# Will this change to a Trainium2 kernel pass its check?

The kernel runs 3 model parts in a row (sana, mpt1b, qwenmoe) on the 8 cores of one Trainium2 chip. It is written with Tile and Bass and kept as a source tree under src/, which a build step joins into one file. The check builds it, runs it in the instruction-level simulator with the race detector on, and compares the outputs with a reference. The source before the change passes.

## The change

~~~diff
--- a/src/mpt1b/order.py
+++ b/src/mpt1b/order.py
@@ -19,6 +19,8 @@
             ln_in.turn(k, i + 1)
         qkv.values(k, i)
         qkv.turn(k, i)
+        if i == 0:
+            ln_mid.put_means(k)
         if i:
             attend.mix(k, i - 1)
     ln_mid.scale_weight(k, 2)
--- a/src/sana/order.py
+++ b/src/sana/order.py
@@ -71,7 +71,7 @@
     mix.attend(k, 3)
     mix.turn(k, 3)
     ln_mid.put_means(k)
-    alibi.make(k)
+    next_mid.share_means(k)
 def mlp(k):
     acts.use(k, acts.GELU)
     pe.warm(k, 26, 4)
@@ -100,12 +100,11 @@
     pe.warm(k, 8, 4)
     up.step(k, 3)
     up.turn(k, 3)
-    next_mid.share_means(k)
+    alibi.make(k)
     acts.use(k, acts.LOG_EXP)
     pe.warm(k, 24, 4)
     down.step(k, 0)
     pe.warm(k, 10, 4)
     for t in range(1, 4):
         down.step(k, t)
-    next_mid.put_means(k)
 
~~~

## Review

The change moves three calls: share_means of next_mid and alibi.make swap places in src/sana/order.py, and put_means of the MPT layer moves from the end of the Sana order to step 0 of src/mpt1b/order.py. Where are put_means, share_means, next_mid and alibi defined and called?

~~~text
$ grep -rnE 'put_means|share_means|next_mid|ln_mid|alibi' src
src/mpt1b/ln_mid.py:8:def share_means(k):
src/mpt1b/ln_mid.py:10:    ln_cols.share_means(k, NORM, "m.wo")
src/mpt1b/ln_mid.py:11:def put_means(k):
src/mpt1b/ln_mid.py:12:    ln_cols.put_means(k, NORM, "m.wo")
src/mpt1b/alibi.py:16:    nc.vector.tensor_scalar(b["m.neg"][:], b["m.slope"][:], -1.0, None, ALU.mult).then_inc(k.sem("alibi"), 1)
src/mpt1b/alibi.py:17:    nc.vector.wait_ge(k.sem("alibi"), 1)
src/mpt1b/alibi.py:20:        nc.vector.scalar_tensor_tensor(b["m.alibi"][:, h, :], gap, b["m.neg"][:, h : h + 1], mask, ALU.mult, ALU.add).then_inc(k.sem("alibi"), 1)
src/mpt1b/order.py:2:from src.mpt1b import attend, ln_in, ln_mid, out, qkv
src/mpt1b/order.py:17:            ln_mid.scale_weight(k, i - 1)
src/mpt1b/order.py:24:    ln_mid.scale_weight(k, 2)
src/mpt1b/order.py:26:    ln_mid.scale_weight(k, 3)
src/mpt1b/order.py:31:    ln_mid.turn(k, 0)
src/mpt1b/order.py:32:    ln_mid.share(k, 0)
src/mpt1b/order.py:35:    ln_mid.turn(k, 1)
src/mpt1b/order.py:36:    ln_mid.share(k, 1)
src/mpt1b/plan.py:16:    "m.alibi": ("keep", 13120, (P, 2, 384), F32),
src/mpt1b/up.py:5:from src.mpt1b.ln_mid import NORM
src/mpt1b/attend.py:16:        nc.vector.wait_ge(k.sem("alibi"), 3)
src/mpt1b/attend.py:19:        s, p, bias = b["m.s"][:, h, 0:width], b["m.p"][:, h, 0:width], b["m.alibi"][:, h, 384 - width : 384]
src/mpt1b/out.py:4:from src.mpt1b import ln_mid
src/mpt1b/out.py:10:        nc.tensor.wait_ge(k.sem("mid_m"), ln_mid.NORM.means + 5)
src/mpt1b/out.py:16:    ln_cols.center(k, ln_mid.NORM, i, n, acc, b["m.res"][:, i, :], b["mlnmv"][:, i, 0:1], b["m.x1"][:, i, :], b["m.zs"])
src/sana/ln_mid.py:10:def share_means(k):
src/sana/ln_mid.py:14:    ln_cols.share_means(k, NORM, "sana.wo", "bo")
src/sana/ln_mid.py:15:def put_means(k):
src/sana/ln_mid.py:17:    ln_cols.put_means(k, NORM, "sana.wo")
src/sana/order.py:2:from src.mpt1b import alibi
src/sana/order.py:3:from src.mpt1b import ln_mid as next_mid
src/sana/order.py:4:from src.sana import dense, down, ln_in, ln_mid, mix, out, plan, project, state, up
src/sana/order.py:32:    ln_mid.clear(k)
src/sana/order.py:47:            ln_mid.share_means(k)
src/sana/order.py:51:            alibi.load(k, t - 2)
src/sana/order.py:73:    ln_mid.put_means(k)
src/sana/order.py:74:    alibi.make(k)
src/sana/order.py:80:    ln_mid.turn(k, 0)
src/sana/order.py:83:    ln_mid.turn(k, 1)
src/sana/order.py:86:    ln_mid.turn(k, 2)
src/sana/order.py:88:    ln_mid.turn(k, 3)
src/sana/order.py:90:    ln_mid.root(k, 0)
src/sana/order.py:92:    ln_mid.root(k, 1)
(57 lines in all)
~~~

The definitions lie in src/mpt1b/ln_mid.py, src/mpt1b/alibi.py and a shared ln_cols module. What is the order of the Sana layer around alibi.make?

~~~text
$ cat -n src/sana/order.py | sed -n '1,80p'
1	from src.common import acts, consts, exchange, pe, stream
2	from src.mpt1b import alibi
3	from src.mpt1b import ln_mid as next_mid
4	from src.sana import dense, down, ln_in, ln_mid, mix, out, plan, project, state, up
5	def load(k, loads):
6	    exchange.open_doors(k)
7	    consts.fill(k)
8	    plan.clear_chunks(k)
9	    ln_in.load(k, 0, k.nc.scalar)
10	    consts.load_tables(k)
11	    consts.load_vectors(k, 0, k.nc.scalar)
12	    k.core = k.nc.sync.partition_id()
13	    k.head0 = plan.first_column(k.nc.sync, k.core)
14	    k.nc.sync.wait_ge(k.sem("chunks"), 2)
15	    stream.issue(k, loads[0:1])
16	    ln_in.load(k, 1, k.nc.sync)
17	    stream.issue(k, loads[1:2])
18	    k.nc.gpsimd.wait_ge(k.sem("chunks"), 2)
19	    k.nc.gpsimd.wait_ge(stream.filled(k, "sana.wv"), 16 * plan.HEAD_PARTS)
20	    consts.load_vectors(k, 1, k.nc.gpsimd)
21	    dense.load_rows(k)
22	    plan.load_rests(k)
23	    for t in (2, 3):
24	        ln_in.load(k, t, k.nc.sync)
25	    stream.issue(k, loads[2:3])
26	    out.load(k)
27	    out.add_bias(k)
28	    stream.issue(k, loads[3:])
29	def attention(k):
30	    acts.use(k, acts.LOG_EXP)
31	    state.clear(k)
32	    ln_mid.clear(k)
33	    up.clear(k)
34	    ln_in.measure(k, 0)
35	    consts.cast_tables(k)
36	    ln_in.normalize(k, 0)
37	    consts.turn_vectors(k, 0)
38	    ln_in.turn(k, 0)
39	    ln_in.measure(k, 1)
40	    pe.warm(k, 20, 1)
41	    for t in range(4):
42	        project.keys(k, t)
43	        if t < 3:
44	            ln_in.normalize(k, t + 1)
45	            ln_in.turn(k, t + 1)
46	        if t == 2:
47	            ln_mid.share_means(k)
48	        if t < 2:
49	            ln_in.measure(k, t + 2)
50	        else:
51	            alibi.load(k, t - 2)
52	        project.values(k, t)
53	    consts.turn_vectors(k, 1)
54	    up.prepare(k)
55	    k.nc.gpsimd.wait_ge(k.sem("door"), 16)
56	    project.query(k, 0)
57	    state.gather(k)
58	    project.query(k, 1)
59	    project.turn_query(k, 0)
60	    mix.attend(k, 0)
61	    project.query(k, 2)
62	    mix.turn(k, 0)
63	    project.turn_query(k, 1)
64	    mix.attend(k, 1)
65	    project.query(k, 3)
66	    mix.turn(k, 1)
67	    project.turn_query(k, 2)
68	    mix.attend(k, 2)
69	    project.turn_query(k, 3)
70	    mix.turn(k, 2)
71	    mix.attend(k, 3)
72	    mix.turn(k, 3)
73	    ln_mid.put_means(k)
74	    alibi.make(k)
75	def mlp(k):
76	    acts.use(k, acts.GELU)
77	    pe.warm(k, 26, 4)
78	    out.step(k, 0)
79	    out.step(k, 1)
80	    ln_mid.turn(k, 0)
~~~

Which file holds ln_cols and where are its share_means, its put_means and its users?

~~~text
$ grep -rnE 'ln_cols|def share_means|def put_means' src
src/mpt1b/ln_mid.py:1:from src.common import ln_cols
src/mpt1b/ln_mid.py:7:NORM = ln_cols.ColumnNorm("mmid", TILES0, 2, 5, CHUNKS0, COLS, DIM, F_MID, (128, 128))
src/mpt1b/ln_mid.py:8:def share_means(k):
src/mpt1b/ln_mid.py:10:    ln_cols.share_means(k, NORM, "m.wo")
src/mpt1b/ln_mid.py:11:def put_means(k):
src/mpt1b/ln_mid.py:12:    ln_cols.put_means(k, NORM, "m.wo")
src/mpt1b/ln_mid.py:14:    ln_cols.share(k, NORM, i, k.buf["m.x1"][:, i, :])
src/mpt1b/ln_mid.py:16:    ln_cols.root(k, NORM, i)
src/mpt1b/ln_mid.py:19:    ln_cols.turn(k, NORM, i, b["m.zs"], b["m.h2O"][:, i, :])
src/mpt1b/ln_mid.py:23:    ln_cols.scale_weight(k, k.nc.vector, [k.buf[f"m.up{j}"][:, c, :] for c in range(4)], G_M + 4 * j)
src/mpt1b/out.py:1:from src.common import ln_cols
src/mpt1b/out.py:16:    ln_cols.center(k, ln_mid.NORM, i, n, acc, b["m.res"][:, i, :], b["mlnmv"][:, i, 0:1], b["m.x1"][:, i, :], b["m.zs"])
src/sana/ln_mid.py:1:from src.common import ln_cols
src/sana/ln_mid.py:7:NORM = ln_cols.ColumnNorm("mid", 0, 0, 0, 0, COLS, DIM, F_MID, BLOCKS)
src/sana/ln_mid.py:10:def share_means(k):
src/sana/ln_mid.py:14:    ln_cols.share_means(k, NORM, "sana.wo", "bo")
src/sana/ln_mid.py:15:def put_means(k):
src/sana/ln_mid.py:17:    ln_cols.put_means(k, NORM, "sana.wo")
src/sana/ln_mid.py:22:    ln_cols.turn(k, NORM, t, b["zs"], b["h2O"][:, t, :], b["h2R"][0 : BLOCKS[2], t, :])
src/sana/ln_mid.py:25:    ln_cols.root(k, NORM, t)
src/sana/up.py:1:from src.common import ln_cols
src/sana/up.py:28:    ln_cols.scale_weight(k, nc.gpsimd, [w[:, c, :] for c in range(CHUNKS)], G_M)
src/sana/out.py:4:from src.common import ln_cols
src/sana/out.py:29:    ln_cols.center(k, ln_mid.NORM, t, n, acc, x1, b["mid0"][:, t : t + 1], x1, b["zs"])
src/sana/out.py:31:    ln_cols.share(k, ln_mid.NORM, t, k.buf["x1"][:, t, :])
src/common/ln_cols.py:18:def share_means(k, s, weight, rows=None):
src/common/ln_cols.py:26:def put_means(k, s, weight):
~~~

Where does the MPT plan place the tiles?

~~~text
$ cat -n src/mpt1b/plan.py | sed -n '1,80p'
1	from src.common.kit import BF, F32, P
2	from src.common.stream import NARROW, narrow
3	from src.mpt1b.config import CHUNKS, COLS, DIM, DOWN_PARTS, MID, QK, TILES, V
4	from src.sana import config as sana
5	CORE = ("core_a", "core_b", "hbm")
6	SHARDS = {
7	    "mpt1b_w_q": (None, CORE), "mpt1b_w_k": (None, CORE), "mpt1b_w_v": (None, CORE), "mpt1b_w_o": (None, CORE),
8	    "mpt1b_w_up": (None, CORE), "mpt1b_w_down": (CORE, None), "mpt1b_slope": (CORE,),
9	}
10	BUFFERS = {
11	    "m.h": ("a", 0, (P, TILES, CHUNKS, P), BF),
12	    "m.mixT": ("b", 0, (P, TILES, CHUNKS, P), BF),
13	    "m.h2T": ("a", 0, (P, TILES, CHUNKS, P), BF),
14	    "m.res": ("keep", 4832, (P, TILES, COLS), BF),
15	    "m.x1": ("keep", 7072, (P, TILES, COLS), F32),
16	    "m.alibi": ("keep", 13120, (P, 2, 384), F32),
17	    "m.slope": ("keep", 16192, (P, 2), BF),
18	    "m.neg": ("keep", 17472, (P, 2), F32),
19	    "mmidst": ("keep", 16224, (P, TILES, 1, 6), F32),
20	    "mmidgot": ("keep", 16320, (P, TILES, 8, 6), F32),
21	    "mlnst": ("keep", 16896, (P, TILES, 4, 6), F32),
22	    "mlnmv": ("keep", 17184, (P, TILES, 2), F32),
23	    "mlntmp": ("keep", 17216, (P, TILES), F32),
24	    "mlnr": ("keep", 17248, (P, TILES), F32),
25	    "mmidmv": ("keep", 17280, (P, TILES, 2), F32),
26	    "mmidtmp": ("keep", 17312, (P, TILES), F32),
27	    "mmidr": ("keep", 17344, (P, TILES), F32),
28	    "mmidws": ("work", 34976, (P, CHUNKS), F32),
29	    "mmidwm": ("work", 35040, (P, CHUNKS), F32),
30	    "mmidwb": ("work", 35104, (P, CHUNKS), F32),
31	    "mmidwg": ("work", 35168, (P, 8, CHUNKS), F32),
32	    "mmidmean": ("work", 35680, (P, TILES), F32),
33	    "m.max": ("keep", 17376, (P, 6), F32),
34	    "m.sum": ("keep", 17408, (P, 6), F32),
35	    "m.inv": ("keep", 17440, (P, 6), F32),
36	    "m.qkT": ("work", 0, (P, 4, TILES * P), BF),
37	    "m.v": ("work", 3072, (P, TILES, COLS), BF),
38	    "m.s": ("work", 4608, (P, 2, 384), F32),
39	    "m.p": ("work", 7680, (P, 2, 384), BF),
40	    "m.pT": ("work", 9216, (P, 2, 384), BF),
41	    "m.mixO": ("work", 10976, (P, TILES, COLS), BF),
42	    "m.zs": ("work", 14048, (P, 2, COLS), BF),
43	    "m.h2O": ("work", 15200, (P, TILES, COLS), BF),
44	    "m.z": ("work", 24736, (P, 2, DIM), BF),
45	    "m.gap": ("work", 24736, (P, 2, 384), F32),
46	    "m.qk": ("work", 32928, (P, 2, 512), BF),
47	}
48	MLP_BUFFERS = {
49	    "m.part": ("b", 0, (P, TILES, DIM), BF),
50	    "m.got": ("ring", NARROW, (P, 2, 8, COLS), BF),
51	    "m.y1_0": ("a", 0, (P, 8, COLS), BF),
52	    "m.y1_1": ("a", 4096, (P, 8, COLS), BF),
53	    "m.ys": ("work", 12512, (P, TILES, COLS), BF),
54	    "m.hid": ("work", 32928, (P, 2, 512), BF),
55	    "m.hidT": ("work", 16736, (P, TILES, 8, P), BF),
56	    "m.y1_2": ("a", 8192, (P, 8, COLS), BF),
57	}
58	def _chunks(source):
59	    return lambda slot: [(slot[:, :, 0 : source.shape[1]], source.rearrange("(c p) n -> p c n", p=P))]
60	def _pieces(source, n):
61	    width = DIM // n
62	    rows = source.rearrange("(c p) n -> p c n", p=P)
63	    return lambda slot: [(slot[:, :, width * j : width * (j + 1)], rows[:, :, width * j : width * (j + 1)]) for j in range(n)]
64	def loads(k):
65	    i, square, more, w = k.ins, (CHUNKS, COLS), (CHUNKS, COLS + 2), k.ins["mpt1b_w_up"]
66	    places = {"v": (10, None), "q": (0, sana.KV + 6), "k": (1, sana.KV + 7), "o": (11, None)}
67	    first = [(f"m.w{n}", narrow(j), more if n == "o" else square, _chunks(i[f"mpt1b_w_{n}"][:, :]), after) for n, (j, after) in places.items()]
68	    free = (sana.QUERY + 3, sana.OUT + 3, sana.OUT + 3, sana.UP + 3)
69	    up = [(f"m.up{j}", narrow(2 + j), (4, MID), _chunks(w[512 * j : 512 * (j + 1), :]), free[j]) for j in range(4)]
70	    w = i["mpt1b_w_down"]
71	    places = (narrow(6), narrow(7), ("work", 24736), narrow(0))
72	    free = (sana.DOWN + 3, sana.DOWN + 3, V[1], QK[2])
73	    down = [(f"m.down{j}", places[j], (2, DIM), _pieces(w[COLS * j : COLS * (j + 1), :], DOWN_PARTS[j]), free[j]) for j in range(4)]
74	    return first, up, down
~~~

mmidwg lies in work at 35168. The hazards are the shared means buffers and the semaphore order. How do the Sana tiles share these bytes?

~~~text
$ cat -n src/sana/plan.py | sed -n '1,80p'
1	import concourse.bass as bass
2	from src.common.kit import BF, F32, P
3	from src.common.stream import wide
4	from src.sana.config import BROW, CHUNKS, COLS, DIM, HEAD_COLS, ONES, REPEATED, TILES
5	CORE = ("core_a", "core_b", "hbm")
6	SHARDS = {
7	    "sana_w_o": (None, CORE), "sana_b_o": (CORE,),
8	    "sana_w_mup": (None, CORE), "sana_b_mup": (CORE,), "sana_w_mdown": (None, CORE), "sana_b_mdown": (CORE,),
9	}
10	BUFFERS = {
11	    "x": ("c", 0, (P, TILES, DIM), BF),
12	    "h": ("a", 0, (P, TILES, CHUNKS, P), BF),
13	    "mixT": ("b", 0, (P, TILES, CHUNKS, P), BF),
14	    "h2T": ("a", 0, (P, TILES, CHUNKS, P), BF),
15	    "hidT": ("b", 0, (P, TILES, CHUNKS, P), BF),
16	    **{f"y0_{t}": ("c", 4480 * t, (P, 8, COLS), BF) for t in range(TILES)},
17	    "brow": ("keep", 1408, (1, BROW), BF),
18	    "bo": ("keep", 2560, (P, COLS), BF),
19	    "xres": ("keep", 4832, (P, TILES, COLS), BF),
20	    "x1": ("keep", 7072, (P, TILES, COLS), F32),
21	    "lnst": ("keep", 11552, (P, TILES, 5, 6), F32),
22	    "lnmv": ("keep", 12032, (P, TILES, 2), F32),
23	    "lntmp": ("keep", 12064, (P, TILES), F32),
24	    "lnr": ("keep", 12096, (P, TILES), F32),
25	    "midst": ("keep", 12128, (P, TILES, 1, 6), F32),
26	    "midgot": ("keep", 12224, (P, TILES, 8, 6), F32),
27	    "midmv": ("keep", 12992, (P, TILES, 2), F32),
28	    "midtmp": ("keep", 13024, (P, TILES), F32),
29	    "midr": ("keep", 13056, (P, TILES), F32),
30	    "midmean": ("keep", 1024, (P, TILES), F32),
31	    "mid0": ("keep", 1056, (P, TILES), F32),
32	    "bvec": ("work", 30464, (P, COLS), F32),
33	    "ut": ("work", 31584, (P, 2, COLS), F32),
34	    "midwg": ("work", 33824, (P, 8, 19), F32),
35	    "midws": ("work", 34432, (P, 19), F32),
36	    "midwm": ("work", 34528, (P, 19), F32),
37	    "midwb": ("work", 34624, (P, 19), F32),
38	    "bcol": ("work", 35488, (P, CHUNKS), BF),
39	    "kt": ("work", 0, (P, TILES, HEAD_COLS), BF),
40	    "vt": ("work", 2304, (P, TILES, HEAD_COLS), BF),
41	    "qs": ("work", 4608, (P, 2, HEAD_COLS), BF),
42	    "qT": ("work", 5760, (P, 3, TILES * P), BF),
43	    "saug": ("work", 8832, (P, 3, 132), BF),
44	    "den": ("work", 9632, (P, 2, 3, 4), F32),
45	    "rec": ("work", 9728, (P, 2, 3, 4), F32),
46	    "ms": ("work", 9824, (P, 2, HEAD_COLS), BF),
47	    "mixO": ("work", 10976, (P, TILES, 256), BF),
48	    "mixR": ("work", 13024, (32, TILES, P), BF),
49	    "zs": ("work", 14048, (P, 2, HEAD_COLS), BF),
50	    "h2O": ("work", 15200, (P, TILES, 256), BF),
51	    "h2R": ("work", 17248, (32, TILES, P), BF),
52	    "hs": ("work", 18272, (P, 2, HEAD_COLS), BF),
53	    "hidO": ("work", 19424, (P, TILES, 256), BF),
54	    "hidR": ("work", 21472, (32, TILES, P), BF),
55	    "ys": ("work", 22496, (P, TILES, COLS), BF),
56	}
57	def first_column(engine, core):
58	    first = core * HEAD_COLS - ((core + 1) >> 3) * REPEATED
59	    return engine.snap(first.with_bounds(min_val=0, max_val=DIM - HEAD_COLS))
60	def _heads(k, source, bias):
61	    def parts(slot):
62	        cols = bass.ds(k.head0, HEAD_COLS)
63	        rows = source[0:2176, cols].rearrange("(k p) c -> p k c", p=P)
64	        last = [(slot[0:ONES, 17, :], source[2176:DIM, cols]), (slot[ONES : ONES + 1, 17, :], bias[cols].unsqueeze(0))]
65	        return [(slot[:, 0:17, :], rows), *last]
66	    return parts
67	def clear_chunks(k):
68	    v, b = k.nc.vector, k.buf
69	    for name in ("sana.wk", "sana.wv", "sana.wq"):
70	        v.memset(b[name][ONES:P, 17, :], 0.0)
71	    v.memset(b["sana.wo"][0:REPEATED, 14, :], 0.0)
72	    for name in ("sana.wup", "sana.wdown"):
73	        v.memset(b[name][96:P, 17, :], 0.0)
74	    v.memset(b["h"][ONES:P, :, 17, :], 0.0).then_inc(k.sem("chunks"), 1)
75	    v.wait_ge(k.sem("chunks"), 1)
76	    v.memset(b["h"][ONES : ONES + 1, :, 17, :], 1.0).then_inc(k.sem("chunks"), 1)
77	def _by_core(source, rows):
78	    n = DIM // rows
79	    per = source[0 : rows * n].rearrange("(r f) c -> r f c", f=rows)
80	    def parts(slot):
~~~

The order files place share_means earlier, at line 74 of src/sana/order.py, and put_means later, at step 0 of the MPT loop. What do share_means and put_means of ln_cols read, write, wait for and increment, and on which engines?

~~~text
$ cat -n src/common/ln_cols.py | sed -n '1,80p'
1	from dataclasses import dataclass
2	from src.common.consts import EPS
3	from src.common.exchange import arrival, gather_rows
4	from src.common.kit import ALU, AX
5	from src.common.norm import inverse_root_on_pool, stats
6	from src.common.outbox import turn_out
7	@dataclass(frozen=True)
8	class ColumnNorm:
9	    tag: str
10	    tiles: int
11	    sums: int
12	    means: int
13	    gains: int
14	    cols: int
15	    width: int
16	    flips: tuple
17	    blocks: tuple
18	def share_means(k, s, weight, rows=None):
19	    nc, b, sem = k.nc, k.buf, k.sem("mid_w")
20	    sums, chunks = b[s.tag + "ws"], b[weight].shape[1]
21	    nc.vector.tensor_reduce(sums[:, 0:chunks], b[weight][:, :, 0 : s.cols], AX.X, ALU.add).then_inc(sem, 1)
22	    if rows is not None:
23	        nc.vector.tensor_reduce(sums[:, chunks : chunks + 1], b[rows][:], AX.X, ALU.add).then_inc(sem, 1)
24	    nc.gpsimd.wait_ge(sem, s.sums + (1 if rows is None else 2))
25	    gather_rows(k, b[s.tag + "wg"][:], sums[:], arrival(k, s.tag + "w", 0))
26	def put_means(k, s, weight):
27	    nc, b, sem = k.nc, k.buf, k.sem("mid_m")
28	    mean, back, w = b[s.tag + "wm"], b[s.tag + "wb"], b[weight]
29	    chunks = w.shape[1]
30	    high, low = w[:, :, s.cols], w[:, :, s.cols + 1]
31	    nc.vector.wait_ge(arrival(k, s.tag + "w", 0), 16)
32	    nc.vector.tensor_reduce(back[:], b[s.tag + "wg"][:].rearrange("p r c -> p c r"), AX.X, ALU.add).then_inc(sem, 1)
33	    nc.vector.wait_ge(sem, s.means + 1)
34	    nc.vector.tensor_scalar(mean[:], back[:], 1.0 / s.width, None, ALU.mult).then_inc(sem, 1)
35	    nc.vector.wait_ge(sem, s.means + 2)
36	    nc.vector.tensor_copy(high, mean[:, 0:chunks]).then_inc(sem, 1)
37	    nc.vector.wait_ge(sem, s.means + 3)
38	    nc.vector.tensor_copy(back[:, 0:chunks], high).then_inc(sem, 1)
39	    nc.vector.wait_ge(sem, s.means + 4)
40	    nc.vector.tensor_tensor(low, mean[:, 0:chunks], back[:, 0:chunks], op=ALU.subtract).then_inc(sem, 1)
41	def center(k, s, i, n, acc, before, first, x1, z):
42	    nc, b = k.nc, k.buf
43	    mean = b[s.tag + "mean"][:, i : i + 1]
44	    nc.vector.wait_ge(k.full[n % 4], n // 4 + 1)
45	    nc.vector.tensor_reduce(mean, acc[:, s.cols : s.cols + 2], AX.X, ALU.add).then_inc(k.sem("mid_c"), 1)
46	    nc.vector.tensor_tensor(x1, acc[:, 0 : s.cols], before, op=ALU.add).then_inc(k.free[n % 4], 1)
47	    if i >= 2:
48	        m = s.flips[i - 2]
49	        nc.vector.wait_ge(k.full[4 + m % 3], m // 3 + 1)
50	    nc.vector.wait_ge(k.sem("mid_c"), s.tiles + i + 1)
51	    nc.vector.wait_ge(k.free[n % 4], n // 4 + 1)
52	    nc.vector.tensor_scalar(z[:, i % 2, 0 : s.cols], x1, mean, first, ALU.subtract, ALU.subtract).then_inc(k.sem("mid_z"), 1)
53	def share(k, s, i, x1):
54	    nc, b, sem = k.nc, k.buf, k.sem("mid_s")
55	    stats(nc, b[s.tag + "st"][:, i], x1, s.cols).then_inc(sem, 1)
56	    nc.gpsimd.wait_ge(sem, s.tiles + i + 1)
57	    gather_rows(k, b[s.tag + "got"][:, i], b[s.tag + "st"][:, i, 0, :], arrival(k, s.tag, i))
58	def turn(k, s, i, z, main, rest=None):
59	    nc, m = k.nc, s.flips[i]
60	    nc.tensor.wait_ge(k.sem("mid_z"), s.tiles + i + 1)
61	    bank = turn_out(k, m, z[:, i % 2, :], s.blocks)
62	    nc.scalar.wait_ge(k.full[4 + m % 3], m // 3 + 1)
63	    last = nc.scalar.copy(main, bank[:, 0:256])
64	    if rest is not None:
65	        last = nc.scalar.copy(rest, bank[0 : s.blocks[2], 256:384])
66	    last.then_inc(k.free[4 + m % 3], 1)
67	    nc.gpsimd.wait_ge(k.free[4 + m % 3], m // 3 + 1)
68	def root(k, s, i):
69	    nc, b, v = k.nc, k.buf, k.sem("mid_v")
70	    mv, square = b[s.tag + "mv"], b[s.tag + "tmp"][:, i : i + 1]
71	    nc.vector.wait_ge(arrival(k, s.tag, i), 16)
72	    nc.vector.bn_aggr(mv[:, i, :], b[s.tag + "got"][:, i].rearrange("p r s -> p (r s)")).then_inc(v, 1)
73	    nc.vector.wait_ge(v, 2 * (s.tiles + i) + 1)
74	    nc.vector.tensor_scalar(square, mv[:, i, 1:2], EPS[0], None, ALU.add).then_inc(v, 1)
75	    nc.gpsimd.wait_ge(v, 2 * (s.tiles + i) + 2)
76	    inverse_root_on_pool(k, b[s.tag + "r"][:, i : i + 1], square).then_inc(k.sem("mid_p"), 1)
77	def scale_weight(k, engine, chunks, gain):
78	    for j, w in enumerate(chunks):
79	        g = k.buf["cols"][:, gain + j : gain + j + 1]
80	        engine.tensor_scalar(w, w, g, None, ALU.mult).then_inc(k.sem("mid_g"), 1)
~~~

NORM in src/mpt1b/ln_mid.py is built with TILES0, 2, 5 and CHUNKS0. Which waits stand there?

~~~text
$ cat -n src/mpt1b/ln_mid.py | sed -n '1,30p'
1	from src.common import ln_cols
2	from src.common.exchange import arrival, gather_rows
3	from src.common.stream import filled
4	from src.mpt1b.config import COLS, DIM, F_MID, G_M
5	from src.sana.config import CHUNKS as CHUNKS0
6	from src.sana.config import TILES as TILES0
7	NORM = ln_cols.ColumnNorm("mmid", TILES0, 2, 5, CHUNKS0, COLS, DIM, F_MID, (128, 128))
8	def share_means(k):
9	    k.nc.vector.wait_ge(filled(k, "m.wo"), 16)
10	    ln_cols.share_means(k, NORM, "m.wo")
11	def put_means(k):
12	    ln_cols.put_means(k, NORM, "m.wo")
13	def share(k, i):
14	    ln_cols.share(k, NORM, i, k.buf["m.x1"][:, i, :])
15	def root(k, i):
16	    ln_cols.root(k, NORM, i)
17	def turn(k, i):
18	    b = k.buf
19	    ln_cols.turn(k, NORM, i, b["m.zs"], b["m.h2O"][:, i, :])
20	    gather_rows(k, b["m.h2T"][:, i].rearrange("p (r g) f -> p r (g f)", g=2), b["m.h2O"][:, i, :], arrival(k, "mh2", i))
21	def scale_weight(k, j):
22	    k.nc.vector.wait_ge(filled(k, f"m.up{j}"), 16)
23	    ln_cols.scale_weight(k, k.nc.vector, [k.buf[f"m.up{j}"][:, c, :] for c in range(4)], G_M + 4 * j)
~~~

share_means in src/mpt1b/ln_mid.py waits for the fill of m.wo on the vector engine. The load of m.wo has slot narrow(11) and no free condition in src/mpt1b/plan.py, after the loads of v, q and k, and q and k wait on sana.KV + 6 and + 7. On which queue and in what order does the stream issue loads and what do its waits mean?

~~~text
$ cat -n src/common/stream.py | sed -n '1,80p'
1	from src.common.arena import start_of
2	from src.common.kit import BF, P
3	WIDE, NARROW = 10_368, 8_192
4	TAIL = 12 * NARROW + 64
5	def wide(j):
6	    return ("ring", WIDE * j)
7	def narrow(j):
8	    return ("ring", NARROW * j)
9	def place_loads(k, loads):
10	    for name, (region, offset), shape, _, _ in loads:
11	        k.buf[name] = k.nc.alloc_sbuf_tensor_at(name, [P, *shape], BF, offset=start_of(region) + offset)
12	def filled(k, name):
13	    return k.sem(f"filled.{name}")
14	def issue(k, loads):
15	    sp = k.nc.sync
16	    for name, _, _, parts, after in loads:
17	        if after is not None:
18	            sp.wait_ge(k.full[after % 4], after // 4 + 1)
19	        for slot_part, source in parts(k.buf[name]):
20	            sp.dma_start(out=slot_part, in_=source).then_inc(filled(k, name), 16)
~~~

stream.issue waits on the sync engine for full counts and then starts the loads in list order. The lines show mmidwg in work from 35168 over 8 x 16 x 4 = 512 bytes if CHUNKS is 16, and bcol at work 35488; gather_rows writes mmidwg from all cores, now at the end of attention. Which lines read or write bcol, and what are the CHUNKS values?

~~~text
$ grep -rnE '\[f?"(bcol|bvec|ut|brow)"\]|bcol|^ *(CHUNKS|COLS|DIM|TILES|KV|QUERY|OUT|UP|DOWN|TURN[A-Z_]*|F_[A-Z]+|HEAD_COLS|V|QK|ATTEND)\b.*=' src
src/mpt1b/config.py:1:TILES = 3
src/mpt1b/config.py:2:DIM = 2048
src/mpt1b/config.py:3:CHUNKS = 16
src/mpt1b/config.py:4:COLS = 256
src/mpt1b/config.py:8:QK, V, SCORE, ATTEND, OUT = (28, 30, 36), (29, 33, 39), (31, 37, 42), (34, 40, 45), (44, 47, 48)
src/mpt1b/config.py:9:UP = ((49, 50), (55, 56), (64, 65))
src/mpt1b/config.py:10:DOWN = ((51, 52, 53, 54), (61, 66, 67, 70), (71, 72, 73, 74))
src/mpt1b/config.py:13:TURN, REDUCE, SIDE_END = 4, 7, 11
src/qwenmoe/config.py:2:DIM = 2048
src/qwenmoe/config.py:3:CHUNKS = 16
src/qwenmoe/config.py:4:COLS = 256
src/sana/config.py:1:TILES = 4
src/sana/config.py:2:DIM = 2240
src/sana/config.py:3:CHUNKS = 18
src/sana/config.py:6:COLS = 280
src/sana/config.py:10:KV, QUERY, MIX, OUT, UP, DOWN, ACC_END = 0, 8, 12, 16, 20, 24, 28
src/sana/plan.py:38:    "bcol": ("work", 35488, (P, CHUNKS), BF),
src/sana/dense.py:15:        pairs.append((b["ones"][0:1, :], b["brow"][0:1, bias : bias + COLS]))
src/sana/dense.py:20:    row, at = k.buf["brow"], 0
src/sana/up.py:16:    nc.vector.tensor_copy(b["bcol"][:], b["cols"][:, B_M : B_M + CHUNKS]).then_inc(k.sem("bcol"), 1)
src/sana/up.py:17:    nc.tensor.wait_ge(k.sem("bcol"), 1)
src/sana/up.py:22:    pairs = [(b["bcol"][:, c : c + 1].to_broadcast([P, P]), w[:, c, :]) for c in range(CHUNKS)]
src/sana/up.py:23:    pairs.append((b["ones"][0:1, :], b["brow"][0:1, B_UP : B_UP + COLS]))
src/sana/up.py:26:    nc.scalar.copy(b["bvec"][:], k.bank[SIDE][:, 0:COLS]).then_inc(k.free[SIDE], 1)
src/sana/up.py:35:    ut = b["ut"][:, t % 2, :]
src/sana/up.py:40:    nc.vector.scalar_tensor_tensor(ut, acc, b["midr"][:, t : t + 1], b["bvec"][:], ALU.mult, ALU.add).then_inc(k.free[n % 4], 1)
~~~

With 64 bytes per sender, row 5 of mmidwg spans 35488 to 35552, which holds the bcol bytes. The lines of src/sana/order.py put state.gather, mix.attend and up.prepare before the moved share. What does up.prepare read, write and wait for on the vector and pool engines?

~~~text
$ cat -n src/sana/up.py | sed -n '1,80p'
1	from src.common import ln_cols
2	from src.common.arena import SIDE
3	from src.common.exchange import arrival
4	from src.common.kit import ACT, ALU, P
5	from src.common.outbox import post, turn_out
6	from src.common.pe import chain
7	from src.common.stream import filled
8	from src.sana.config import B_M, B_UP, BIAS, BLOCKS, BROW_PARTS, CHUNKS, COLS, F_UP, G_M, UP
9	from src.sana.dense import product
10	from src.sana.plan import COL_PARTS, COL_RESTS
11	def clear(k):
12	    k.nc.vector.memset(k.buf["hidR"][:], 0.0)
13	def prepare(k):
14	    nc, b, w = k.nc, k.buf, k.buf["sana.wup"]
15	    nc.vector.wait_ge(k.free[SIDE], BIAS)
16	    nc.vector.tensor_copy(b["bcol"][:], b["cols"][:, B_M : B_M + CHUNKS]).then_inc(k.sem("bcol"), 1)
17	    nc.tensor.wait_ge(k.sem("bcol"), 1)
18	    nc.tensor.wait_ge(filled(k, "sana.wup"), 16 * COL_PARTS)
19	    nc.tensor.wait_ge(k.sem("rest.sana.wup"), 16 * COL_RESTS)
20	    nc.tensor.wait_ge(k.sem("brow"), 16 * BROW_PARTS)
21	    nc.tensor.wait_ge(k.free[SIDE], BIAS)
22	    pairs = [(b["bcol"][:, c : c + 1].to_broadcast([P, P]), w[:, c, :]) for c in range(CHUNKS)]
23	    pairs.append((b["ones"][0:1, :], b["brow"][0:1, B_UP : B_UP + COLS]))
24	    chain(nc, k.bank[SIDE][:, 0:COLS], pairs).then_inc(k.full[SIDE], 1)
25	    nc.scalar.wait_ge(k.full[SIDE], BIAS + 1)
26	    nc.scalar.copy(b["bvec"][:], k.bank[SIDE][:, 0:COLS]).then_inc(k.free[SIDE], 1)
27	    nc.gpsimd.wait_ge(k.full[SIDE], BIAS + 1)
28	    ln_cols.scale_weight(k, nc.gpsimd, [w[:, c, :] for c in range(CHUNKS)], G_M)
29	def step(k, t):
30	    nc, b, n = k.nc, k.buf, UP + t
31	    if t == 0:
32	        nc.tensor.wait_ge(k.sem("mid_g"), CHUNKS)
33	    nc.tensor.wait_ge(arrival(k, "h2", t), 32)
34	    acc = product(k, n, t, "h2T", "sana.wup", COL_PARTS)
35	    ut = b["ut"][:, t % 2, :]
36	    nc.vector.wait_ge(k.sem("mid_p"), t + 1)
37	    if t >= 2:
38	        nc.vector.wait_ge(k.sem("up_h"), t - 1)
39	    nc.vector.wait_ge(k.full[n % 4], n // 4 + 1)
40	    nc.vector.scalar_tensor_tensor(ut, acc, b["midr"][:, t : t + 1], b["bvec"][:], ALU.mult, ALU.add).then_inc(k.free[n % 4], 1)
41	    if t >= 2:
42	        m = F_UP[t - 2]
43	        nc.scalar.wait_ge(k.full[4 + m % 3], m // 3 + 1)
44	    nc.scalar.wait_ge(k.free[n % 4], n // 4 + 1)
45	    nc.scalar.activation(b["hs"][:, t % 2, 0:COLS], ut, ACT.Gelu_apprx_tanh).then_inc(k.sem("up_h"), 1)
46	def turn(k, t):
47	    nc, b = k.nc, k.buf
48	    m = F_UP[t]
49	    nc.tensor.wait_ge(k.sem("up_h"), t + 1)
50	    bank = turn_out(k, m, b["hs"][:, t % 2, :], BLOCKS)
51	    nc.vector.wait_ge(k.full[4 + m % 3], m // 3 + 1)
52	    nc.vector.tensor_copy(b["hidO"][:, t, :], bank[:, 0:256])
53	    nc.vector.tensor_copy(b["hidR"][0:24, t, :], bank[0:24, 256:384]).then_inc(k.free[4 + m % 3], 1)
54	    nc.gpsimd.wait_ge(k.free[4 + m % 3], m // 3 + 1)
55	    post(k, b["hidT"], b["hidO"], b["hidR"], "hid", t)
~~~

up.prepare makes the tensor engine read bcol and the pool wait for full[SIDE] at BIAS + 1 (lines 17 to 28 of src/sana/up.py), before state.gather in src/sana/order.py. share_means of the MPT layer now follows mix.attend and mix.turn. Which waits of src/sana/mix.py tie the vector and pool engines to other cores?

~~~text
$ cat -n src/sana/mix.py | sed -n '1,60p'
1	from src.common.arena import SIDE
2	from src.common.kit import ALU, P
3	from src.common.outbox import post, turn_out
4	from src.sana.config import F_MIX, F_QUERY, GROUPS, MIX, STATE
5	def attend(k, t):
6	    nc, b, v = k.nc, k.buf, k.sem("mix_v")
7	    n, m = MIX + t, F_QUERY[t]
8	    if t == 0:
9	        nc.tensor.wait_ge(k.free[SIDE], STATE + 1)
10	    nc.tensor.wait_ge(k.free[4 + m % 3], m // 3 + 1)
11	    nc.tensor.wait_ge(k.free[n % 4], n // 4)
12	    acc = k.bank[n % 4]
13	    for g, w in GROUPS:
14	        last = nc.tensor.matmul(acc[:, 132 * g : 132 * g + 132], b["qT"][0:w, g, P * t : P * (t + 1)], b["saug"][0:w, g, :], start=True, stop=True)
15	    last.then_inc(k.full[n % 4], 1)
16	    den, rec, ms = b["den"][:, t % 2], b["rec"][:, t % 2], b["ms"][:, t % 2, :]
17	    parts = acc[:, 0:396].rearrange("p (g c) -> p g c", g=3)
18	    nc.vector.wait_ge(k.full[n % 4], n // 4 + 1)
19	    nc.vector.tensor_scalar(den, parts[:, :, 128:132], 1e-6, None, ALU.add).then_inc(v, 1)
20	    nc.vector.wait_ge(v, 2 * t + 1)
21	    nc.vector.reciprocal(rec, den).then_inc(v, 1)
22	    nc.vector.wait_ge(v, 2 * t + 2)
23	    if t >= 2:
24	        m = F_MIX[t - 2]
25	        nc.vector.wait_ge(k.full[4 + m % 3], m // 3 + 1)
26	    num = parts[:, 0:2, 0:128].rearrange("p g (h f) -> p g h f", f=32)
27	    nc.vector.tensor_tensor(ms[:, 0:256].rearrange("p (g h f) -> p g h f", g=2, f=32), num, rec[:, 0:2, :].unsqueeze(3).to_broadcast([P, 2, 4, 32]), op=ALU.mult)
28	    nc.vector.tensor_scalar(ms[:, 256:288], acc[:, 264:296], rec[:, 2, 0:1], None, ALU.mult).then_inc(k.free[n % 4], 1)
29	def turn(k, t):
30	    nc, b = k.nc, k.buf
31	    n, m = MIX + t, F_MIX[t]
32	    nc.tensor.wait_ge(k.free[n % 4], n // 4 + 1)
33	    bank = turn_out(k, m, b["ms"][:, t % 2, :], (128, 128, 32))
34	    nc.scalar.wait_ge(k.full[4 + m % 3], m // 3 + 1)
35	    nc.scalar.copy(b["mixO"][:, t, :], bank[:, 0:256])
36	    nc.scalar.copy(b["mixR"][:, t, :], bank[0:32, 256:384]).then_inc(k.free[4 + m % 3], 1)
37	    nc.gpsimd.wait_ge(k.free[4 + m % 3], m // 3 + 1)
38	    post(k, b["mixT"], b["mixO"], b["mixR"], "mix", t)
~~~

src/sana/order.py showed the local order of the pool. Which cross-core waits (arrival and door) stand in src, and which of them lie between the bcol read and the moved share?

~~~text
$ grep -rnE 'wait_ge\((arrival|k\.sem\("door|k\.sem\("sent)|return_credit|"sent"|"door"' src
src/mpt1b/down.py:2:from src.common.exchange import arrival, gather_rows, return_credit, scatter_columns
src/mpt1b/down.py:47:    nc.tensor.wait_ge(arrival(k, "mpart", piece), 16)
src/mpt1b/down.py:55:        return_credit(k, "m.credit")
src/mpt1b/ln_in.py:13:    k.nc.sync.wait_ge(arrival(k, "y0", i), 16)
src/mpt1b/ln_in.py:16:    k.nc.vector.wait_ge(arrival(k, "y0", i), 16)
src/mpt1b/up.py:9:        nc.tensor.wait_ge(arrival(k, "mh2", i), 16)
src/mpt1b/up.py:32:    engine.wait_ge(arrival(k, "mh2", 0), 16)
src/mpt1b/out.py:11:    nc.tensor.wait_ge(arrival(k, "mmix", i), 16)
src/qwenmoe/rows.py:17:    engine.wait_ge(arrival(k, "qpart", 0), 16)
src/qwenmoe/rows.py:20:    nc.tensor.wait_ge(arrival(k, "qx", 0), 16)
src/qwenmoe/rows.py:21:    nc.tensor.wait_ge(arrival(k, "qpart", 0), 16)
src/qwenmoe/out.py:9:    nc.tensor.wait_ge(arrival(k, "qmix", 0), 16)
src/sana/down.py:9:    nc.tensor.wait_ge(arrival(k, "hid", t), 32)
src/sana/order.py:55:    k.nc.gpsimd.wait_ge(k.sem("door"), 16)
src/sana/up.py:33:    nc.tensor.wait_ge(arrival(k, "h2", t), 32)
src/sana/out.py:25:    nc.tensor.wait_ge(arrival(k, "mix", t), 32)
src/schedule.py:94:    k.nc.gpsimd.wait_ge(k.sem("sent"), 16 * ROW_SENDS)
src/schedule.py:137:    k.nc.gpsimd.wait_ge(k.sem("sent"), 16 * SENDS)
src/common/exchange.py:6:    k.nc.gpsimd.remote_sem_update_broadcast(k.sem("door"), k.sem("sent"), bir_kernel_barrier=GROUP)
src/common/exchange.py:8:    return k.nc.gpsimd.remote_dma_broadcast_einops(dst, src, remote_sem=sem, local_sem=k.sem("sent"), **pattern)
src/common/exchange.py:17:def return_credit(k, name):
src/common/exchange.py:18:    k.nc.gpsimd.remote_sem_update_broadcast(k.sem(name), k.sem("sent"))
src/common/ln_cols.py:31:    nc.vector.wait_ge(arrival(k, s.tag + "w", 0), 16)
src/common/ln_cols.py:71:    nc.vector.wait_ge(arrival(k, s.tag, i), 16)
~~~

The list of arrivals showed midw as the one a core's vector engine meets before the moved share; its send at step t == 2 precedes up.prepare. Does the check report row 5 of mmidwg against bcol as a race?

## Verdict

1. The change sends the m.wo sums (share_means) at the end of Sana attention, before out.step, makes the ALiBi table after up.turn 3, and puts the means in MPT step 0.
2. Deadlock: m.wo follows sync waits for products KV + 6 and KV + 7, both ahead of the moved share. mid_w and mid_m keep their order on vector. That closes the deadlock hazard.
3. mmidwg starts at work 35168, 64 bytes per sender: row 5 is 35488 to 35552. bcol lies at 35488, 18 x 2 = 36 bytes. Vector writes it and tensor reads it in up.prepare.
4. Before, the sender had passed out.step, whose mix arrivals each core posts on its pool after the wait for full[SIDE] at BIAS + 1 (src/sana/up.py line 27). That ordered the remote write after every bcol read.
5. Now the sender has met the door (src/sana/order.py line 55), which exchange.open_doors signals at the start of load, and the midw arrival, which each core sends at t == 2; both are sent before up.prepare. state.gather, mix.attend and mix.turn wait locally. Nothing orders the write from core 5 into another core against that core's bcol write and read. This risk weighs most: a data race.

Forecast: data race.

## The check

~~~text
tile_stack_sana_mpt1b_qwenmoe.py: 44 modules, 1784 lines
E   concourse.bass_interp.WorkerRaceCondition: Worker process crashed during simulation: 1 (exit code 1), 2 (exit code 1), 4 (exit code 1), 5 (exit code 1), 8 (exit code 1)
E   Worker 1 raised bass_rust.RaceCondition: Multi-core race on timed_kernel/mmidwg_172: prior op issued by core 0, current op issued by core 5 (detected on core 0)
E   WRITE(timed_kernel/mmidwg_172) without proper synchronization with prior op READ(timed_kernel/bcol_134) which is core 0 PE instruction #239, but this WRITE is only synchronized with core 0 PE instructions through #183.
E   Prior Instruction I-826 :  PE Matmult wait:S[free7]>=2 out=[dt.float32@bank7_set:[[512, 128], [1, 280]]] in=[dt.bfloat16@timed_kernel/sana.wup_234_set:[[5040, 128], [1, 280]], dt.bfloat16@timed_kernel/bcol_134_set:[[18, 128], [0, 128]]] start_tensor_calc=True stop_tensor_calc=False tile_size=(128, 128) tile_position=(0, 0)  layer=timed_kernel
E   Current Instruction I-1130 :  PL RemoteDMABroadcastHostgenTriggerAnt wait:S[mid_w]>=3 out=[dt.float32@timed_kernel/mmidwg_172_set:[[128, 128], [1, 128]]] in=[dt.float32@timed_kernel/mmidws_169_set:[[16, 128], [1, 16]]] contiguous_bytes=64 remote_sem=162 remote_sem_name=got.mmidw0 local_sem_update=SyncUpdate(sync_type='semaphore', id=119, ant_name='sent', update_mode='sem-add-imm', update_value=16, update_reg=None) src_stride_d=0 src_stride_i=262144 src_stride_j=0 dst_stride_s=64 dst_stride_i=262144 dst_stride_j=0 dim_i=128 dim_j=1 dst_shared=False cce=0 cce_dtype=0 replica_group_size=8 port_peer_only=False  layer=timed_kernel
E   Prior READ AP: PhysicalAccessPattern(ap=[[18, 128], [0, 128]], offset=0, dtype=dt.bfloat16, dynamic_ap_info=None, memref='timed_kernel/bcol_134', memsetref='timed_kernel/bcol_134_set', shape_register=None, bass_ap=None)
E   Current WRITE AP: PhysicalAccessPattern(ap=[[128, 128], [1, 16]], offset=80, dtype=dt.float32, dynamic_ap_info=None, memref='timed_kernel/mmidwg_172', memsetref='timed_kernel/mmidwg_172_set', shape_register=None, bass_ap=None)
E   Shadow view of prior READ:436
E   Shadow view of current WRITE:720
E   Prior Instruction Traceback:
E     File "test_sim_stack_sana_mpt1b_qwenmoe.py", line 1161, in test_tile_stack_sana_mpt1b_qwenmoe
E       _rtest()
E     File "test_sim_stack_sana_mpt1b_qwenmoe.py", line 867, in test_tile_stack_sana_mpt1b_qwenmoe
E       _ret = tile_stack_sana_mpt1b_qwenmoe_kernel(tc, ins, outs)
E     File "src/main.py:8, in tile_stack_sana_mpt1b_qwenmoe_kernel
E       schedule__run(tc, ins, outs)
E     File "src/schedule.py:40, in schedule__run
E       sana_order__attention(k)
E     File "src/sana/order.py:54, in sana_order__attention
E       sana_up__prepare(k)
E     File "src/sana/up.py:24, in sana_up__prepare
E       common_pe__chain(nc, k.bank[common_arena__SIDE][:, 0:sana_config__COLS], pairs).then_inc(k.full[common_arena__SIDE], 1)
E     File "src/common/pe.py:4, in common_pe__chain
E       last = nc.tensor.matmul(out, lhsT, rhs, start=first and i == 0, stop=close and i == len(pairs) - 1)
E   Current Instruction Traceback:
E     File "test_sim_stack_sana_mpt1b_qwenmoe.py", line 1161, in test_tile_stack_sana_mpt1b_qwenmoe
E       _rtest()
E     File "test_sim_stack_sana_mpt1b_qwenmoe.py", line 867, in test_tile_stack_sana_mpt1b_qwenmoe
E       _ret = tile_stack_sana_mpt1b_qwenmoe_kernel(tc, ins, outs)
E     File "src/main.py:8, in tile_stack_sana_mpt1b_qwenmoe_kernel
E       schedule__run(tc, ins, outs)
E     File "src/schedule.py:40, in schedule__run
E       sana_order__attention(k)
E     File "src/sana/order.py:74, in sana_order__attention
E       mpt1b_ln_mid__share_means(k)
E     File "src/mpt1b/ln_mid.py:10, in mpt1b_ln_mid__share_means
E       common_ln_cols__share_means(k, mpt1b_ln_mid__NORM, "m.wo")
E     File "src/common/ln_cols.py:25, in common_ln_cols__share_means
E       common_exchange__gather_rows(k, b[s.tag + "wg"][:], sums[:], common_exchange__arrival(k, s.tag + "w", 0))
E     File "src/common/exchange.py:10, in common_exchange__gather_rows
...
E       return k.nc.gpsimd.remote_dma_broadcast_einops(dst, src, remote_sem=sem, local_sem=k.sem("sent"), **pattern)
E     File "concourse/bass.py", line 830, in remote_dma_broadcast_einops
E   (The other workers' errors are in this exception's `raised`, and on stderr.)
1 failed
~~~

## Finding the cause

The check reports the race: the write of mmidwg by core 5 against the read of bcol on core 0 by tensor instruction 239. Offset 80 elements x 4 = 320 bytes puts it at work 35488. Which tile and which cores do the other workers' messages name?

~~~text
$ grep -rnE 'Multi-core race|without proper|RaceCondition:' check.log
31:bass_rust.RaceCondition: Multi-core race on timed_kernel/mmidwg_172: prior op issued by core 0, current op issued by core 5 (detected on core 0)
100:bass_rust.RaceCondition: Multi-core race on timed_kernel/mmidwg_172: prior op issued by core 7, current op issued by core 5 (detected on core 7)
168:bass_rust.RaceCondition: Multi-core race on timed_kernel/mmidwg_172: prior op issued by core 4, current op issued by core 5 (detected on core 4)
236:bass_rust.RaceCondition: Multi-core race on timed_kernel/mmidwg_172: prior op issued by core 1, current op issued by core 5 (detected on core 1)
304:bass_rust.RaceCondition: Multi-core race on timed_kernel/mmidwg_172: prior op issued by core 3, current op issued by core 5 (detected on core 3)
370:E   concourse.bass_interp.WorkerRaceCondition: Worker process crashed during simulation: 1 (exit code 1), 2 (exit code 1), 4 (exit code 1), 5 (exit code 1), 8 (exit code 1)
371:E   Worker 1 raised bass_rust.RaceCondition: Multi-core race on timed_kernel/mmidwg_172: prior op issued by core 0, current op issued by core 5 (detected on core 0)
372:E   WRITE(timed_kernel/mmidwg_172) without proper synchronization with prior op READ(timed_kernel/bcol_134) which is core 0 PE instruction #239, but this WRITE is only synchronized with core 0 PE instructions through #183.
~~~

src/sana/plan.py lines 34 to 38 put midwb at 34624 with 19 x 4 = 76 bytes, to 34700, and src/mpt1b/plan.py puts mmidws at 34976. Is any other tile of src placed from 30000 on in work, where 34720 to 34756 could hold bcol?

~~~text
$ grep -rnE '"work", (2[4-9]|3[0-9])[0-9]{3}\)?,?|alloc_sbuf_tensor_at' src
src/mpt1b/plan.py:28:    "mmidws": ("work", 34976, (P, CHUNKS), F32),
src/mpt1b/plan.py:29:    "mmidwm": ("work", 35040, (P, CHUNKS), F32),
src/mpt1b/plan.py:30:    "mmidwb": ("work", 35104, (P, CHUNKS), F32),
src/mpt1b/plan.py:31:    "mmidwg": ("work", 35168, (P, 8, CHUNKS), F32),
src/mpt1b/plan.py:32:    "mmidmean": ("work", 35680, (P, TILES), F32),
src/mpt1b/plan.py:44:    "m.z": ("work", 24736, (P, 2, DIM), BF),
src/mpt1b/plan.py:45:    "m.gap": ("work", 24736, (P, 2, 384), F32),
src/mpt1b/plan.py:46:    "m.qk": ("work", 32928, (P, 2, 512), BF),
src/mpt1b/plan.py:54:    "m.hid": ("work", 32928, (P, 2, 512), BF),
src/mpt1b/plan.py:71:    places = (narrow(6), narrow(7), ("work", 24736), narrow(0))
src/sana/plan.py:32:    "bvec": ("work", 30464, (P, COLS), F32),
src/sana/plan.py:33:    "ut": ("work", 31584, (P, 2, COLS), F32),
src/sana/plan.py:34:    "midwg": ("work", 33824, (P, 8, 19), F32),
src/sana/plan.py:35:    "midws": ("work", 34432, (P, 19), F32),
src/sana/plan.py:36:    "midwm": ("work", 34528, (P, 19), F32),
src/sana/plan.py:37:    "midwb": ("work", 34624, (P, 19), F32),
src/sana/plan.py:38:    "bcol": ("work", 35488, (P, CHUNKS), BF),
src/common/arena.py:24:        k.buf[name] = k.nc.alloc_sbuf_tensor_at(name, list(shape), dtype, offset=start_of(region) + offset)
src/common/stream.py:11:        k.buf[name] = k.nc.alloc_sbuf_tensor_at(name, [P, *shape], BF, offset=start_of(region) + offset)
src/common/consts.py:15:    "vecs0": ("work", 30208, (ROWS[0], P), BF),
src/common/consts.py:16:    "vecs1": ("work", 29952, (ROWS[1], P), BF),
src/common/consts.py:20:    "tables": ("work", 27808, (P, 532), F32),
~~~

The log lines name mmidwg and sender core 5 on cores 0, 7, 4, 1 and 3, and bcol as the other tile for core 0; the placement list shows the bytes 34700 to 34976 of work free of Sana tiles. Does the kernel pass with bcol at 34720, outside the bytes that the earlier gather of means writes?

The message of worker 1 names the write of mmidwg sent by core 5 against the read of bcol by tensor instruction 239 on core 0; the lines for cores 7, 4, 1 and 3 name mmidwg and core 5 too. Offset 80 elements is 320 bytes: work 35168 + 320 = 35488, where src/sana/plan.py line 38 places bcol. src/sana/up.py line 24 reads it. Line 74 of src/sana/order.py, where the change put next_mid.share_means, lets core 5 send before out.step, knowing of another core that it had signalled the door and that its midw sums left at t == 2, both ahead of up.prepare. The old place came after the mix arrivals, which follow that read. Moving bcol to 34720, after midwb (34624 + 76 = 34700), ends the overlap: 34720 + 36 = 34756, below mmidws at 34976.

~~~diff
--- a/src/sana/plan.py
+++ b/src/sana/plan.py
@@ -35,7 +35,7 @@
     "midws": ("work", 34432, (P, 19), F32),
     "midwm": ("work", 34528, (P, 19), F32),
     "midwb": ("work", 34624, (P, 19), F32),
-    "bcol": ("work", 35488, (P, CHUNKS), BF),
+    "bcol": ("work", 34720, (P, CHUNKS), BF),
     "kt": ("work", 0, (P, TILES, HEAD_COLS), BF),
     "vt": ("work", 2304, (P, TILES, HEAD_COLS), BF),
     "qs": ("work", 4608, (P, 2, HEAD_COLS), BF),
~~~

The check likely passes. The bytes of mmidwg then carry no Sana tile that a remote write could meet. m.qk (32928 to 34976) covers the new bcol, but it is a tile of the MPT layer, likely written after the later tensor products of Sana, so that reuse is likely ordered.

~~~text
tile_stack_sana_mpt1b_qwenmoe.py: 44 modules, 1784 lines
Relative error of output 0 in the simulator: 2.815e-03
Relative error of output 1 in the simulator: 4.233e-03
Relative error of output 2 in the simulator: 5.200e-03
1 passed
~~~

## Why

src/mpt1b/plan.py places mmidwg at work 35168, 64 bytes per sender, so the row of core 5 starts at 35488, where src/sana/plan.py placed bcol. The change moved next_mid.share_means in src/sana/order.py from after up.turn 3 to before out.step. Ahead of it, core 5 had waited for the door and the midw sums, which each core's pool issues ahead of up.prepare in source order. The RaceCondition on core 0 names that write against the bcol read. With bcol at 34720 and the moved calls kept, the check passed. In these runs, with mmidwg and bcol on shared bytes, the gather raced when placed before the waits for the mix arrivals and held when placed after them; at the early place it held once the two tiles shared no bytes.

Read before the verdict: src/sana/order.py:1-80, src/mpt1b/plan.py:1-80, src/sana/plan.py:1-80, src/common/ln_cols.py:1-80, src/mpt1b/ln_mid.py:1-30, src/common/stream.py:1-80, src/sana/up.py:1-80, src/sana/mix.py:1-60.
